# Will this change to a Trainium2 kernel pass its check?

The kernel runs 3 model parts in a row (fnetl, yuan, dsdec) on the 8 cores of one Trainium2 chip. It is written with Tile and Bass and kept as a source tree under src/, which a build step joins into one file. The check builds it, runs it in the instruction-level simulator with the race detector on, and compares the outputs with a reference. The source before the change passes.

## The change

~~~diff
--- a/src/common/plan.py
+++ b/src/common/plan.py
@@ -149,8 +149,8 @@
     "Y2T": ("W8", 0, (128, 8, 24, 2), bf),
     "SG3": ("W9", 0, (128, 6, 24), bf),
     "GT3": ("W2", 0, (128, 2, 6, 24), f32),
-    "FR0": ("F", 0, (128, 8, 192), bf),
-    "FR1": ("F", 3072, (128, 8, 192), bf),
+    "FR0": ("B", 0, (128, 8, 192), bf),
+    "FR1": ("B", 3072, (128, 8, 192), bf),
     "FS0": ("W9", 576, (128, 8, 24), bf),
     "FS1": ("W9", 960, (128, 8, 24), bf),
     "HID3": ("W9", 1344, (128, 6, 24), bf),
--- a/src/dsdec/stage_attend.py
+++ b/src/dsdec/stage_attend.py
@@ -32,21 +32,22 @@
     return kit.pe.tick(ins)
 def new_score(kit):
     nc, a, pe = kit.nc, kit.arena, kit.pe
-    for b in range(MINE):
-        for k in range(KC + 1):
+    for k in range(KC + 1):
+        for b in range(MINE):
             rows = 128 if k < KC else 64
             out = a.bank(2, 1)[32 * b : 32 * b + 32, :]
             ins = nc.tensor.matmul(out, a["QP"][:rows, k, b, :], a["LNT"][:rows, k, b : b + 1], start=k == 0, stop=k == KC)
     return pe.tick(ins)
-def softmax(kit, counts):
+def maximum(kit, i, count):
+    kit.pe.hold(kit.nc.vector, count)
+    bank = kit.arena.bank(i, 512 if i < 2 else 1, rows=ROWS)
+    kit.dve.tick(kit.nc.vector.tensor_reduce(kit.arena["STAT"][:ROWS, 16 + i : 17 + i], bank, AX.X, ALU.max))
+def softmax(kit):
     nc, a, pe, act, dve = kit.nc, kit.arena, kit.pe, kit.act, kit.dve
     stat = a["STAT"]
     top, total = stat[:ROWS, 16:19], stat[:ROWS, 24:27]
     low, whole, rate = (stat[:ROWS, 32 + j : 33 + j] for j in range(3))
     banks = [a.bank(0, 512, rows=ROWS), a.bank(1, 512, rows=ROWS), a.bank(2, 1, rows=ROWS)]
-    for i, bank in enumerate(banks):
-        pe.hold(nc.vector, counts[i])
-        dve.tick(nc.vector.tensor_reduce(top[:, i : i + 1], bank, AX.X, ALU.max))
     dve.chain()
     dve.hold(nc.scalar, dve.tick(nc.vector.tensor_reduce(low, top, AX.X, ALU.max, negate=True)))
     done = []
@@ -99,19 +100,26 @@
         made = new_token.key_column(kit, 7)
         for line, count in placed:
             line.hold(nc.tensor, count)
-        counts = [scores(kit, 0)]
+        s.ends(pe, a["GQ"])
+        counts = [scores(kit, half) for half in range(2)]
+        s.ends(pe, *a.get(*(f"{name}{b}" for name in ("LATT", "ROTT") for b in range(MINE))))
+        pe.hold(nc.gpsimd, counts[1])
+        kit.pool.chain()
+        for part in range(2):
+            kit.pool.tick(nc.gpsimd.memset(a[f"FR{part}"][:], 0.0))
+        s.ends(kit.pool, *a.get("FR0", "FR1"))
+        maximum(kit, 0, counts[0])
         turned = new_token.turned(kit, made, 7, 3)
-        counts.append(scores(kit, 1))
+        maximum(kit, 1, counts[1])
         dve.hold(nc.tensor, turned)
-        counts.append(new_score(kit))
-        done, fresh, rate = softmax(kit, counts)
+        maximum(kit, 2, new_score(kit))
+        done, fresh, rate = softmax(kit)
         pe.hold(nc.scalar, context(kit, done, fresh))
         dve.hold(nc.scalar)
         act.tick(nc.scalar.mul(a["CTX"][:ROWS, :], a.bank(6, 512, rows=ROWS), rate))
         s.ends(act, a["CTX"])
         s.last()
-        s.ends(pe, *a.get(*(f"{name}{b}" for name in ("LATT", "ROTT") for b in range(MINE))))
-        s.ends(pe, *a.get("QP", "GQ", "CB", "LNB", "M3", "KT", "LNT", "PR", "PD", "PRT", "LAT0", "LAT1", "LAT2"))
+        s.ends(pe, *a.get("QP", "CB", "LNB", "M3", "KT", "LNT", "PR", "PD", "PRT", "LAT0", "LAT1", "LAT2"))
         s.ends(act, *a.get("QP", "DR", "STAT", "EPS", "PR", "PRT"))
         s.ends(dve, *a.get("QP", "KT", "LNB", "GCR", "LNT", "STAT", "PR", "PD", "PRT", "CB"))
         s.ends_all(pe, act, dve)
--- a/src/dsdec/stage_out.py
+++ b/src/dsdec/stage_out.py
@@ -5,9 +5,6 @@
     nc, a, pe, act, dve = kit.nc, kit.arena, kit.pe, kit.act, kit.dve
     with kit.section("dsdec_out") as s:
         kit.stream.feed(until="WD3:0", after=(kit.pool, kit.pool.tick(nc.gpsimd.nop())))
-        nc.vector.memset(a["FR0"][:], 0.0)
-        dve.tick(nc.vector.memset(a["FR1"][:], 0.0))
-        s.ends(dve, *a.get("FR0", "FR1"))
         turned = a.bank(2, 2 * KC * B, dtype=mybir.dt.bfloat16).rearrange("p (h k t) -> p h k t", h=2, k=KC)
         for head in range(2):
             for k in range(KC):
--- a/src/fnetl/stage_ffn.py
+++ b/src/fnetl/stage_ffn.py
@@ -8,6 +8,7 @@
 ALL = 8 * HALF
 BIAS_BANK = 7
 EVEN_BANKS, AHEAD = (5, 6, 7, 0, 1, 2, 3, 4), 6
+FIRST_FOLDS = 4
 def residual(kit):
     nc, a, dve, pool = kit.nc, kit.arena, kit.dve, kit.pool
     both = a["STAT"][:, 0:KD]
@@ -101,11 +102,10 @@
 def even_down(kit):
     a, pe, act, dve = kit.arena, kit.pe, kit.act, kit.dve
     with kit.section("fnetl_even_down") as s:
-        folds = FoldHalves(kit, ("WQ", range(KD)))
-        folds.steps(2)
-        down(kit, s, EVEN, EVEN_BANKS, made=AHEAD, meanwhile=lambda m: folds.steps(2))
+        down(kit, s, EVEN, EVEN_BANKS, made=AHEAD)
         kit.stream.feed(until="LAT2", after=(pe, 1))
         s.ends_all(pe, act, dve)
+        FoldHalves(kit, ("WQ", range(FIRST_FOLDS, KD))).steps(KD)
         s.last()
         s.ends(pe, *a.get("H1", "WD1"))
         s.ends(act, *a.get("WQ", "FOLD", "YGA"))
--- a/src/fnetl/stage_norm.py
+++ b/src/fnetl/stage_norm.py
@@ -4,6 +4,7 @@
 from src.fnetl import stage_ffn
 from src.fnetl.config import EVEN, HALF, KD, ODD, ROWS, part_of
 from src.yuan import enter
+from src.yuan.prepare import FoldHalves
 HALVES = (slice(0, 4 * HALF), slice(4 * HALF, 8 * HALF))
 def summed(kit, s, part, place, banks):
     for h, bank in enumerate(banks):
@@ -17,11 +18,15 @@
         count, rate = norm.centered(kit, full, banks, sums, vec(kit, "fnetl_g_b0"), tokens=HALF, meanwhile=lambda: stage_ffn.even_down_ahead(kit, 0, 4))
         act.hold(nc.vector, count)
         dve.chain()
-        enter.run(kit, s, a["CV"][:, :, :HALF], rate, a.bank(4, HALF), lambda: stage_ffn.even_down_ahead(kit, 4, stage_ffn.AHEAD))
+        folds = FoldHalves(kit, ("WQ", range(stage_ffn.FIRST_FOLDS)))
+        def meanwhile():
+            stage_ffn.even_down_ahead(kit, 4, stage_ffn.AHEAD)
+            folds.steps(stage_ffn.FIRST_FOLDS)
+        enter.run(kit, s, a["CV"][:, :, :HALF], rate, a.bank(4, HALF), meanwhile)
         s.last()
         s.ends(pe, *a.get("CB", "IDF", "X1R", "VB", "SQ", "SQ2", "ONES_B", "H1", "WD1"))
-        s.ends(act, *a.get("VB", "VS", "CV", "SQ", "LNR", "Y0T", "EPS", "SQ2"))
-        s.ends(dve, *a.get("VB", "VS", "CV", "LNR", "Y0T", "VECB"))
+        s.ends(act, *a.get("VB", "VS", "CV", "SQ", "LNR", "Y0T", "EPS", "SQ2", "WQ", "FOLD", "YGA"))
+        s.ends(dve, *a.get("VB", "VS", "CV", "LNR", "Y0T", "VECB", "WQ", "FOLD", "YGA"))
         s.ends_all(pe, act, dve)
 def even(kit):
     nc, a, pe, act, dve = kit.nc, kit.arena, kit.pe, kit.act, kit.dve
--- a/src/schedule.py
+++ b/src/schedule.py
@@ -65,15 +65,16 @@
         exchange.start(sums[1])
         exchange.arrive()
         stage_norm.even(kit)
-        yuan_norm.first(kit)
+        yuan_norm.run(kit, 0)
         exchange.start(inputs[0])
         stage_norm.even_scaled(kit)
         stage_cache.turn(kit, 2, (4, 7, 5, 6))
-        stage_norm.rows(kit, 3)
-        yuan_norm.second(kit)
-        exchange.start(inputs[1], gather(a["LNR"][:, 80:120], a["RATE"][:]))
+        stage_norm.rows(kit, 0)
+        yuan_norm.run(kit, 1)
+        exchange.start(inputs[1])
         exchange.arrive(1)
-        yuan_ffn.first(kit)
+        yuan_ffn.first(kit, lambda s: yuan_norm.rates(kit, s))
+        exchange.start(gather(a["LNR"][:, 80:120], a["RATE"][:]))
         exchange.arrive()
     send(rows_to_root(kit, 0, a["Y0R"][:80, :], lambda rows: rows))
     store(kit, kit.nc.gpsimd, 0)
@@ -90,12 +91,13 @@
     stage_cache.turn(kit, 1, (1, 2, 3, 6, 7))
     stage_attend.run(kit)
     kit.tc.no_sync_barrier()
-    send(*(scatter_rows(a["CTX"][32 * b : 32 * b + 16, :], a["GC"][8 * b : 8 * b + 8]) for b in range(3)))
-    stage_out.run(kit)
+    contexts = [scatter_rows(a["CTX"][32 * b : 32 * b + 16, :], a["GC"][8 * b : 8 * b + 8]) for b in range(3)]
     rows = rows_to_root(kit, 1, a["Y1R"][:], lambda rows: rows.rearrange("t (h f) -> (t h) f", h=2))
     sums = [to_root(flat(a[f"FS{h}"]), a[f"FR{h}"][:], lambda r, h=h: a[f"FR{h}"][:, r, :], own=False) for h in range(2)]
     products = [gather(flat(a[f"OS{h}"]), a[f"GO{h}"][:]) for h in range(2)]
-    with kit.exchange.over(*a.get("GO0", "GO1"), rows.dst, *(part.dst for part in sums)):
+    with kit.exchange.over(*(part.dst for part in (*contexts, *products, rows, *sums))):
+        send(*contexts)
+        stage_out.run(kit)
         kit.exchange.start(*products)
         stage_finish.run(kit)
         send(rows)
--- a/src/yuan/enter.py
+++ b/src/yuan/enter.py
@@ -16,8 +16,9 @@
     s.at(dve.sem, sent, [a["ZR"]])
     dve.hold(nc.scalar, made)
     act.hold(nc.tensor, act.tick(nc.scalar.activation(squares, z, ACTF.Square)))
-    pe.hold(nc.scalar, pe.tick(norm.column_sum(kit, total, squares)))
+    summed = pe.tick(norm.column_sum(kit, total, squares))
     meanwhile()
+    pe.hold(nc.scalar, summed)
     norm.inverse_rms(kit, total, ROWS, 1024, place=a["LNZ"])
     s.ends(act, a["LNZ"])
 
--- a/src/yuan/stage_ffn.py
+++ b/src/yuan/stage_ffn.py
@@ -3,7 +3,7 @@
 from src.common.layout import cols
 from src.yuan.config import FT, KD, LATE, ROWS, T
 SILU, MULT = mybir.ActivationFunctionType.Silu, mybir.AluOpType.mult
-BANKS = ((0, 1), (2, 3), (4, 5), (6, 7))
+BANKS = ((4, 5), (6, 7), (0, 1), (2, 3))
 SHORT = FT[-1][1]
 def outputs(kit, m):
     count, up_from = FT[m][1], 64 if FT[m][1] <= 64 else 0
@@ -21,18 +21,21 @@
                     start=quarter == 0 and k == 0, stop=quarter == 3 and k == at + per - 1,
                 )
     return ins
-def first(kit):
+def first(kit, meanwhile):
     pe = kit.pe
     with kit.section("yuan_ffn_first") as s:
         for m in range(4):
             ins = products(kit, m, 0, 1)
             if m == 0:
                 pe.hold(kit.nc.sync, pe.tick(ins))
+                uses = meanwhile(s)
         pe.hold(kit.nc.gpsimd, pe.tick(ins))
         kit.pool.tick(kit.nc.gpsimd.nop())
         s.last()
         s.ends(pe, *kit.arena.get("IN0", "GATE0", "UP0"))
-        s.ends_all(pe)
+        for line, names in uses.items():
+            s.ends(line, *kit.arena.get(*names))
+        s.ends_all(*uses)
 def run(kit, aside):
     nc, a, pe, act, dve = kit.nc, kit.arena, kit.pe, kit.act, kit.dve
     with kit.section("yuan_ffn") as s:
@@ -83,7 +86,7 @@
             s.ends(dve, a[f"P24{part}"])
         dve.hold(nc.tensor, made[2])
         kit.stream.hold(nc.tensor, "WDN")
-        evacuate.by_receiver(kit, s, KD, (4, 5, 6, 7, 0, 1, 2, 3), product, per_part=8, tokens=ROWS, after_part=last_rows)
+        evacuate.by_receiver(kit, s, KD, (0, 1, 2, 3, 4, 5, 6, 7), product, per_part=8, tokens=ROWS, after_part=last_rows)
         s.last()
         s.ends(pe, *a.get("HID", "WDN"))
         s.ends(act, a["SG"])
--- a/src/yuan/stage_norm.py
+++ b/src/yuan/stage_norm.py
@@ -3,42 +3,30 @@
 from src.common.constants import LAST, vec
 from src.yuan.config import D, KZ, LATE, ROWS
 ACTF, ALU = mybir.ActivationFunctionType, mybir.AluOpType
-TOTAL = 2
-def half(kit, s, part):
+BANKS, TOTAL = (2, 3), 1
+def run(kit, part):
     nc, a, pe, act, dve = kit.nc, kit.arena, kit.pe, kit.act, kit.dve
-    fold.start(kit, part, a["ZR"][:])
-    full, m = fold.receive(kit, s, f"SUM{part}", part), slice(KZ * part, KZ * part + KZ)
-    bank = a.bank(part, 320).rearrange("p (m t) -> p m t", m=KZ)
-    pe.hold(nc.vector, full)
-    scaled = dve.tick(nc.vector.tensor_tensor(a[f"H2T{part}"][:], bank, norm.along(vec(kit, "yuan_g_m", KZ * part, KZ), ROWS), ALU.mult))
-    s.ends(dve, a[f"H2T{part}"])
-    dve.hold(nc.scalar, scaled)
-    squared = act.tick(nc.scalar.activation(a["SQ2"][:, m, :], bank, ACTF.Square))
-    act.hold(nc.vector, squared)
-    dve.tick(nc.vector.tensor_copy(a["X2"][:, m, :], bank))
-    act.hold(nc.tensor, squared)
-    return norm.column_sum(kit, a.bank(TOTAL, ROWS), a["SQ2"][:, m, :], first=part == 0, last=part == 1)
-def first(kit):
-    a, pe, act, dve = kit.arena, kit.pe, kit.act, kit.dve
-    with kit.section("yuan_norm_first") as s:
-        pe.tick(half(kit, s, 0))
+    with kit.section(f"yuan_norm{part}") as s:
+        fold.start(kit, BANKS[part], a["ZR"][:])
+        full, m = fold.receive(kit, s, f"SUM{part}", BANKS[part]), slice(KZ * part, KZ * part + KZ)
+        bank = a.bank(BANKS[part], 320).rearrange("p (m t) -> p m t", m=KZ)
+        pe.hold(nc.vector, full)
+        scaled = dve.tick(nc.vector.tensor_tensor(a[f"H2T{part}"][:], bank, norm.along(vec(kit, "yuan_g_m", KZ * part, KZ), ROWS), ALU.mult))
+        s.ends(dve, a[f"H2T{part}"])
+        dve.hold(nc.scalar, scaled)
+        act.hold(nc.vector, act.tick(nc.scalar.activation(a["SQ2"][:, m, :], bank, ACTF.Square)))
+        dve.tick(nc.vector.tensor_copy(a["X2"][:, m, :], bank))
         s.last()
-        s.ends(pe, *a.get("ZR", "SQ2", "ONES_B", "CB"))
+        s.ends(pe, *a.get("ZR", "CB"))
         s.ends(act, a["SQ2"])
         s.ends(dve, *a.get("X2", "VECB"))
         s.ends_all(pe, act, dve)
-def second(kit):
+def rates(kit, s):
     nc, a, pe, act, dve = kit.nc, kit.arena, kit.pe, kit.act, kit.dve
-    with kit.section("yuan_norm") as s:
-        pe.hold(nc.scalar, pe.tick(half(kit, s, 1)))
-        norm.inverse_rms(kit, a.bank(TOTAL, ROWS), ROWS, D)
-        s.ends(act, a["LNR"])
-        nc.scalar.preload_act_table(ACTF.Silu)
-        dve.chain()
-        dve.tick(nc.vector.tensor_scalar_mul(a["XM"][:], a["X2"][:, :, LATE:], a["MASKS"][:, LAST : LAST + 1]))
-        s.last()
-        s.ends(pe, *a.get("ZR", "SQ2", "ONES_B", "CB"))
-        s.ends(act, *a.get("SQ2", "EPS"))
-        s.ends(dve, *a.get("XM", "MASKS", "X2", "VECB"))
-        s.ends_all(pe, act, dve)
+    pe.hold(nc.scalar, pe.tick(norm.column_sum(kit, a.bank(TOTAL, ROWS), a["SQ2"][:])))
+    norm.inverse_rms(kit, a.bank(TOTAL, ROWS), ROWS, D)
+    s.ends(act, a["LNR"])
+    nc.scalar.preload_act_table(ACTF.Silu)
+    dve.tick(nc.vector.tensor_scalar_mul(a["XM"][:], a["X2"][:, :, LATE:], a["MASKS"][:, LAST : LAST + 1]))
+    return {pe: ("SQ2", "ONES_B"), act: ("EPS",), dve: ("XM", "MASKS", "X2")}
 
~~~

## Review

The diff moves FR0 and FR1 from region F to region B in src/common/plan.py and reorders tiles across several sections. Which tiles share regions B, F, W2, W9 and with what byte offsets, so that the new neighbours of FR0 and FR1 can be named?

~~~text
$ cat -n src/common/plan.py | sed -n '1,80p'
1	from concourse import mybir
2	bf, f32 = mybir.dt.bfloat16, mybir.dt.float32
3	REGIONS = {
4	    "K": 7552,
5	    "A": 44032,
6	    "B": 32768,
7	    "C": 24576,
8	    "D": 16384,
9	    "F": 27648,
10	    "H": 12288,
11	    "OUT": 10240,
12	    "IN": 10240,
13	    "W1": 2560,
14	    "W2": 6144,
15	    "W6": 4864,
16	    "W7": 1280,
17	    "W8": 1280,
18	    "W9": 1664,
19	    "W11": 4096,
20	    "W12": 768,
21	    "W13": 1920,
22	    "W14": 2304,
23	}
24	PLACES = {
25	    "CB": ("K", 0, (128, 444), bf),
26	    "ONES_B": ("K", 1280, (128, 128), bf),
27	    "IDF": ("K", 1536, (128, 128), f32),
28	    "VECB": ("K", 2048, (128, 108), bf),
29	    "YGA": ("K", 2272, (128, 16), f32),
30	    "EPS": ("K", 2336, (128, 1), f32),
31	    "TURN3": ("K", 2368, (128, 2), bf),
32	    "COS2": ("K", 2400, (128, 320), bf),
33	    "SIN2": ("K", 3040, (128, 320), bf),
34	    "M3": ("K", 3680, (128, 128), bf),
35	    "STAT": ("K", 4064, (128, 64), f32),
36	    "LNR": ("K", 4320, (128, 160), f32),
37	    "GCR": ("K", 4960, (3, 512), bf),
38	    "QP": ("K", 5984, (128, 5, 3, 32), bf),
39	    "IMW": ("K", 6944, (128, 2, 128), bf),
40	    "MASKS": ("K", 7488, (128, 3), f32),
41	    "X": ("A", 0, (128, 5, 512), bf),
42	    "CD": ("A", 5120, (128, 4, 1024), bf),
43	    "SD": ("A", 13312, (128, 4, 1024), bf),
44	    "CT": ("A", 21504, (80, 2, 2, 640), bf),
45	    "X1R": ("C", 0, (128, 2, 8, 40), f32),
46	    "CTT": ("A", 26624, (128, 5, 320), bf),
47	    "PT": ("A", 29824, (128, 4, 2, 160), bf),
48	    "XH": ("A", 32384, (80, 2, 512), bf),
49	    "PS": ("A", 34432, (128, 2, 8, 80), bf),
50	    "PX": ("W8", 0, (128, 8, 80), bf),
51	    "TABF": ("C", 8768, (128, 316), f32),
52	    "VECR": ("C", 10816, (128, 128), bf),
53	    "CSN": ("C", 11584, (80, 2, 4, 64), bf),
54	    "Y0R": ("W11", 2048, (128, 1024), bf),
55	    "H1": ("C", 12800, (128, 4, 640), bf),
56	    "WU1": ("D", 0, (128, 8, 512), bf),
57	    "WD1": ("D", 8192, (128, 4, 1024), bf),
58	    "FOLD": ("H", 0, (128, 4, 256), bf),
59	    "VS": ("W1", 0, (128, 8, 80), f32),
60	    "CV": ("W2", 0, (128, 8, 80), f32),
61	    "SQ": ("W2", 2560, (128, 8, 80), bf),
62	    "X1B0": ("W2", 3840, (128, 8, 40), bf),
63	    "X1B1": ("W2", 4480, (128, 8, 40), bf),
64	    "VB": ("W7", 0, (128, 8, 80), bf),
65	    "Y0T": ("W8", 0, (128, 8, 80), bf),
66	    "SUME": ("C", 17920, (128, 8, 320), bf),
67	    "CVE": ("C", 7680, (128, 8, 40), f32),
68	    "SQE": ("C", 8960, (128, 8, 40), bf),
69	    "VBE": ("C", 9600, (128, 8, 40), bf),
70	    "VSE": ("C", 10240, (128, 8, 40), f32),
71	    "SUM0": ("H", 2048, (128, 8, 320), bf),
72	    "SUM1": ("H", 7168, (128, 8, 320), bf),
73	    "OUT0": ("OUT", 0, (128, 8, 320), bf),
74	    "OUT1": ("OUT", 5120, (128, 8, 320), bf),
75	    "IN0": ("IN", 0, (128, 8, 320), bf),
76	    "IN1": ("IN", 5120, (128, 8, 320), bf),
77	    "GATE0": ("A", 0, (128, 8, 688), bf),
78	    "UP0": ("A", 11008, (128, 8, 688), bf),
79	    "GATE1": ("A", 22016, (128, 8, 688), bf),
80	    "UP1": ("A", 33024, (128, 8, 688), bf),
~~~

These lines show region B is 32768 bytes and list places for K, A, C, D, H, OUT, IN and some of the W regions, but no tile of B yet. Which tiles lie in B at bytes 0 to 6144 (FR0 at 0, FR1 at 3072, each 8 x 192 bf16) and what does the rest of the table place in B and F?

~~~text
$ cat -n src/common/plan.py | sed -n '81,160p'
81	    "WQ": ("B", 0, (128, 16, 256), bf),
82	    "WK": ("B", 8192, (128, 16, 256), bf),
83	    "WV": ("B", 16384, (128, 16, 256), bf),
84	    "WO": ("B", 24576, (128, 2, 2048), bf),
85	    "WDN": ("C", 0, (128, 6, 2048), bf),
86	    "ZR": ("W12", 0, (128, 8, 40), bf),
87	    "LNZ": ("K", 4960, (128, 80), f32),
88	    "RATEZ": ("W9", 0, (128, 8, 40), f32),
89	    "CRS": ("W1", 0, (128, 2, 320), f32),
90	    "GZ": ("C", 2560, (128, 8, 320), bf),
91	    "GZC": ("C", 7680, (128, 8, 320), bf),
92	    "PTT": ("D", 0, (128, 2, 3, 320), bf),
93	    "V": ("D", 3840, (128, 3, 256), bf),
94	    "P": ("D", 5376, (128, 2, 3, 320), bf),
95	    "QK": ("D", 9216, (128, 4, 320), bf),
96	    "AB0": ("D", 11776, (128, 2, 2, 320), bf),
97	    "AB1": ("W6", 0, (128, 2, 2, 320), bf),
98	    "MIX": ("D", 14336, (128, 2, 320), bf),
99	    "X2": ("W1", 0, (128, 16, 40), f32),
100	    "GT": ("W2", 0, (128, 2, 2, 320), bf),
101	    "RATE": ("W7", 0, (128, 8, 40), f32),
102	    "SQ2": ("W2", 2560, (128, 16, 40), bf),
103	    "H2T0": ("W2", 3840, (128, 8, 40), bf),
104	    "H2T1": ("W2", 4480, (128, 8, 40), bf),
105	    "HID": ("W6", 0, (128, 6, 320), bf),
106	    "SG": ("W9", 0, (128, 2, 320), bf),
107	    "Y1T": ("W8", 0, (128, 8, 40, 2), bf),
108	    "Y1R": ("W11", 0, (80, 1024), bf),
109	    "XM": ("W11", 0, (128, 16, 24), bf),
110	    "P240": ("W7", 0, (128, 8, 24), bf),
111	    "P241": ("W7", 384, (128, 8, 24), bf),
112	    "WG3": ("A", 0, (128, 16, 684), bf),
113	    "WU3": ("A", 21888, (128, 16, 684), bf),
114	    "LATT0": ("B", 0, (128, 4, 1024), bf),
115	    "LATT1": ("B", 8192, (128, 4, 1024), bf),
116	    "LATT2": ("B", 16384, (128, 4, 1024), bf),
117	    "ROTT0": ("B", 24576, (128, 1024), bf),
118	    "ROTT1": ("B", 26624, (128, 1024), bf),
119	    "ROTT2": ("B", 28672, (128, 1024), bf),
120	    "WQ3": ("D", 0, (128, 16, 384), bf),
121	    "WKV": ("W14", 0, (128, 16, 72), bf),
122	    "LAT0": ("F", 0, (128, 8, 512), bf),
123	    "LAT1": ("F", 8192, (128, 8, 512), bf),
124	    "LAT2": ("F", 16384, (128, 8, 512), bf),
125	    "ROT0": ("F", 24576, (128, 8, 64), bf),
126	    "ROT1": ("F", 25600, (128, 8, 64), bf),
127	    "ROT2": ("F", 26624, (128, 8, 64), bf),
128	    "WUK": ("H", 0, (128, 4, 256), bf),
129	    "WUV": ("H", 2048, (128, 4, 256), bf),
130	    "WUKT": ("B", 30720, (128, 2, 512), bf),
131	    "WO3": ("H", 4096, (128, 2, 2048), bf),
132	    "GX0": ("W2", 0, (128, 8, 192), bf),
133	    "GX1": ("W2", 3072, (128, 8, 192), bf),
134	    "X3T": ("W12", 0, (128, 16, 24), bf),
135	    "GO0": ("OUT", 0, (128, 8, 192), bf),
136	    "GO1": ("OUT", 3072, (128, 8, 192), bf),
137	    "SQQ": ("W9", 0, (128, 16, 24), bf),
138	    "HQ0": ("W9", 768, (128, 8, 24), bf),
139	    "HQ1": ("W9", 1152, (128, 8, 24), bf),
140	    "X4": ("W1", 0, (128, 16, 24), f32),
141	    "DR": ("W2", 0, (128, 576), f32),
142	    "SQ3": ("W2", 2560, (128, 16, 24), bf),
143	    "H3T": ("W2", 3840, (128, 16, 24), bf),
144	    "PR": ("W6", 0, (128, 1040), bf),
145	    "PRT": ("W6", 2080, (128, 9, 96), bf),
146	    "CTX": ("W6", 3808, (128, 512), bf),
147	    "OS0": ("W7", 0, (128, 8, 24), bf),
148	    "OS1": ("W7", 384, (128, 8, 24), bf),
149	    "Y2T": ("W8", 0, (128, 8, 24, 2), bf),
150	    "SG3": ("W9", 0, (128, 6, 24), bf),
151	    "GT3": ("W2", 0, (128, 2, 6, 24), f32),
152	    "FR0": ("F", 0, (128, 8, 192), bf),
153	    "FR1": ("F", 3072, (128, 8, 192), bf),
154	    "FS0": ("W9", 576, (128, 8, 24), bf),
155	    "FS1": ("W9", 960, (128, 8, 24), bf),
156	    "HID3": ("W9", 1344, (128, 6, 24), bf),
157	    "Y2R0": ("W11", 0, (48, 512), bf),
158	    "Y2R1": ("W11", 2048, (48, 512), bf),
159	    "QS": ("OUT", 0, (24, 1224), bf),
160	    "GQ": ("OUT", 2464, (24, 1224), bf),
~~~

FR0 and FR1 now fall inside LATT0, which holds B bytes 0 to 8192, instead of LAT0 in F; GQ at OUT 2464 overlaps GO0 and GO1; SQ2 lies in W2 behind GT. Which engine reads LATT0 last in src/dsdec/stage_attend.py, and which count does the new gpsimd memset wait for?

~~~text
$ cat -n src/dsdec/stage_attend.py | sed -n '1,80p'
1	from concourse import mybir
2	from src.common.constants import BLOCKS
3	from src.dsdec import new_token
4	from src.dsdec.config import B, HEAD_ROW, KC, MINE, TILES
5	ACTF, ALU, AX, BF = mybir.ActivationFunctionType, mybir.AluOpType, mybir.AxisListType, mybir.dt.bfloat16
6	ROWS = 96
7	def place_queries(kit, banks):
8	    nc, a, pe, act, dve = kit.nc, kit.arena, kit.pe, kit.act, kit.dve
9	    out = []
10	    for head in range(2):
11	        turned = a.bank(banks[head], (KC + 1) * B, dtype=BF).rearrange("p (k t) -> p k t", t=B)
12	        for k in range(KC + 1):
13	            rows = 128 if k < KC else 64
14	            first = HEAD_ROW * head + 128 * k
15	            ins = nc.tensor.transpose(turned[:rows, k, :], a["GQ"][:, first : first + rows], a["CB"][:B, :B])
16	        line, engine = (act, nc.scalar) if head else (dve, nc.vector)
17	        copy = nc.scalar.copy if head else nc.vector.tensor_copy
18	        pe.hold(engine, pe.tick(ins))
19	        place = a["QP"][:, :, :, 0:16].rearrange("p k b (r h) -> p k b r h", h=2)[:, :, :, :, head]
20	        copy(place[:, 0:KC], turned[:, 0:KC, :].rearrange("p k (b r) -> p k b r", b=MINE))
21	        last = copy(place[:64, KC], turned[:64, KC, :].rearrange("p (b r) -> p b r", b=MINE))
22	        out.append((line, line.tick(last)))
23	    return out
24	def scores(kit, half):
25	    nc, a = kit.nc, kit.arena
26	    cols = slice(512 * half, 512 * half + 512)
27	    for k in range(KC + 1):
28	        for b in range(MINE):
29	            q, keys = (a["QP"][:, k, b, :], a[f"LATT{b}"][:, k, cols]) if k < KC else (a["QP"][:64, k, b, :], a[f"ROTT{b}"][:64, cols])
30	            out = a.bank(half, 512)[32 * b : 32 * b + 32, :]
31	            ins = nc.tensor.matmul(out, q, keys, start=k == 0, stop=k == KC)
32	    return kit.pe.tick(ins)
33	def new_score(kit):
34	    nc, a, pe = kit.nc, kit.arena, kit.pe
35	    for b in range(MINE):
36	        for k in range(KC + 1):
37	            rows = 128 if k < KC else 64
38	            out = a.bank(2, 1)[32 * b : 32 * b + 32, :]
39	            ins = nc.tensor.matmul(out, a["QP"][:rows, k, b, :], a["LNT"][:rows, k, b : b + 1], start=k == 0, stop=k == KC)
40	    return pe.tick(ins)
41	def softmax(kit, counts):
42	    nc, a, pe, act, dve = kit.nc, kit.arena, kit.pe, kit.act, kit.dve
43	    stat = a["STAT"]
44	    top, total = stat[:ROWS, 16:19], stat[:ROWS, 24:27]
45	    low, whole, rate = (stat[:ROWS, 32 + j : 33 + j] for j in range(3))
46	    banks = [a.bank(0, 512, rows=ROWS), a.bank(1, 512, rows=ROWS), a.bank(2, 1, rows=ROWS)]
47	    for i, bank in enumerate(banks):
48	        pe.hold(nc.vector, counts[i])
49	        dve.tick(nc.vector.tensor_reduce(top[:, i : i + 1], bank, AX.X, ALU.max))
50	    dve.chain()
51	    dve.hold(nc.scalar, dve.tick(nc.vector.tensor_reduce(low, top, AX.X, ALU.max, negate=True)))
52	    done = []
53	    for i, bank in enumerate(banks):
54	        cols = slice(512 * i, 512 * i + 512) if i < 2 else slice(1024, 1025)
55	        ins = nc.scalar.activation(a["PR"][:ROWS, cols], bank, ACTF.Exp, bias=low, accum_out=total[:, i : i + 1])
56	        done.append(act.tick(ins))
57	    act.hold(nc.vector, done[2])
58	    dve.tick(nc.vector.tensor_reduce(whole, total, AX.X, ALU.add))
59	    dve.chain()
60	    dve.tick(nc.vector.reciprocal(rate, whole))
61	    fresh = dve.tick(nc.vector.tensor_scalar_mul(a["PD"][:ROWS, :], a["CB"][:ROWS, BLOCKS : BLOCKS + 3], a["PR"][:ROWS, 1024:1025]))
62	    return done, fresh, rate
63	def context(kit, done, fresh):
64	    nc, a, pe, act, dve = kit.nc, kit.arena, kit.pe, kit.act, kit.dve
65	    ident, prt = a["CB"], a["PRT"]
66	    moved = []
67	    for half in range(2):
68	        act.hold(nc.tensor, done[half])
69	        turned = a.bank(3 + half, 4 * ROWS, dtype=BF)
70	        for t in range(4):
71	            at = 128 * (4 * half + t)
72	            ins = nc.tensor.transpose(turned[:, ROWS * t : ROWS * t + ROWS], a["PR"][:ROWS, at : at + 128], ident[:ROWS, :ROWS])
73	        line, engine = (act, nc.scalar) if half else (dve, nc.vector)
74	        copy = nc.scalar.copy if half else nc.vector.tensor_copy
75	        pe.hold(engine, pe.tick(ins))
76	        moved.append((line, line.tick(copy(prt[:, 4 * half : 4 * half + 4, :].rearrange("p t r -> p (t r)"), turned))))
77	    dve.hold(nc.tensor, fresh)
78	    last = a.bank(5, ROWS, rows=MINE, dtype=BF)
79	    pe.hold(nc.vector, pe.tick(nc.tensor.transpose(last, a["PD"][:ROWS, :], ident[:ROWS, :ROWS])))
80	    moved.append((dve, dve.tick(nc.vector.tensor_copy(prt[:MINE, TILES, :], last))))
~~~

Lines 24 to 32 show that PE reads LATT0 in scores; the first 80 lines did not show the memset wait or the end of the section. In the diff, rates in src/yuan/stage_norm.py puts column_sum and inverse_rms on bank 1 while the ffn products now use banks (0, 1) for the third group. Where are inverse_rms, column_sum, bank, products and outputs defined, and where is inverse_rms called?

~~~text
$ grep -rnE 'def (inverse_rms|column_sum|bank|products|outputs|hold|chain|tick|section|ends|ends_all|last|over|at)\b|inverse_rms\(|^FT\b|^ROWS\b|^LATE\b' src
src/common/norm.py:4:def over(ap, blocks):
src/common/norm.py:8:def column_sum(kit, total, src, *, first=True, last=True):
src/common/norm.py:13:def inverse_rms(kit, total, tokens, width, rows=128, place=None):
src/common/norm.py:53:    return inverse_rms(kit, sums[1], tokens, width, place=rates)
src/common/section.py:13:    def ends(self, line, *tensors):
src/common/section.py:15:    def ends_all(self, *lines):
src/common/section.py:18:    def at(self, sem, value, tensors):
src/common/section.py:20:    def last(self):
src/common/kit.py:19:    def section(self, name):
src/common/arena.py:30:    def bank(self, i, cols, *, rows=128, at=0, dtype=mybir.dt.float32):
src/common/lines.py:6:    def tick(self, instruction):
src/common/lines.py:10:    def hold(self, engine, count=None):
src/common/lines.py:12:    def chain(self):
src/common/stream.py:54:    def hold(self, engine, *keys):
src/common/constants.py:12:ROWS = 0
src/common/exchange.py:32:    def over(self, *outs, rooted=False):
src/fnetl/config.py:2:ROWS = T // 8
src/dsdec/config.py:8:FT = [(128 * m, min(128, HID - 128 * m)) for m in range(6)]
src/dsdec/stage_ffn.py:37:                known, rate = norm.inverse_rms(kit, a.bank(5, B), B, D)
src/dsdec/stage_attend.py:6:ROWS = 96
src/dsdec/stage_queries.py:25:    def products(self, part, *js):
src/dsdec/stage_queries.py:75:        known, rate = norm.inverse_rms(kit, q.total, B, D)
src/yuan/config.py:2:ROWS = T // 8
src/yuan/config.py:7:FT = [(128 * m, min(128, HID - 128 * m)) for m in range(6)]
src/yuan/config.py:9:LATE = 16
src/yuan/stage_ffn.py:8:def outputs(kit, m):
src/yuan/stage_ffn.py:12:def products(kit, m, *quarters):
src/yuan/enter.py:21:    norm.inverse_rms(kit, total, ROWS, 1024, place=a["LNZ"])
src/yuan/stage_norm.py:34:        norm.inverse_rms(kit, a.bank(TOTAL, ROWS), ROWS, D)
~~~

The grep shows inverse_rms at src/common/norm.py line 13, column_sum at line 8, outputs and products at src/yuan/stage_ffn.py lines 8 and 12. Which bank does the third group of products write, is any hold placed on nc.tensor between the groups of first, and which section follows with reads of IN0, IN1 and RATE?

~~~text
$ cat -n src/yuan/stage_ffn.py | sed -n '1,80p'
1	from concourse import mybir
2	from src.common import evacuate, norm
3	from src.common.layout import cols
4	from src.yuan.config import FT, KD, LATE, ROWS, T
5	SILU, MULT = mybir.ActivationFunctionType.Silu, mybir.AluOpType.mult
6	BANKS = ((0, 1), (2, 3), (4, 5), (6, 7))
7	SHORT = FT[-1][1]
8	def outputs(kit, m):
9	    count, up_from = FT[m][1], 64 if FT[m][1] <= 64 else 0
10	    gate, up = (kit.arena.bank(bank, T) for bank in BANKS[m % 4])
11	    return gate[:count, :], up[up_from : up_from + count, :]
12	def products(kit, m, *quarters):
13	    a, (first, count), per = kit.arena, FT[m], KD // 4
14	    for quarter in quarters:
15	        half, at = quarter // 2, per * (quarter % 2)
16	        got = a[f"IN{half}"][:].rearrange("p r (k t) -> p r k t", k=KD // 2)
17	        for k in range(at, at + per):
18	            for out, name in zip(outputs(kit, m), ("GATE", "UP")):
19	                ins = kit.nc.tensor.matmul(
20	                    out, a[f"{name}{half}"][:, k, first : first + count], got[:, :, k, :],
21	                    start=quarter == 0 and k == 0, stop=quarter == 3 and k == at + per - 1,
22	                )
23	    return ins
24	def first(kit):
25	    pe = kit.pe
26	    with kit.section("yuan_ffn_first") as s:
27	        for m in range(4):
28	            ins = products(kit, m, 0, 1)
29	            if m == 0:
30	                pe.hold(kit.nc.sync, pe.tick(ins))
31	        pe.hold(kit.nc.gpsimd, pe.tick(ins))
32	        kit.pool.tick(kit.nc.gpsimd.nop())
33	        s.last()
34	        s.ends(pe, *kit.arena.get("IN0", "GATE0", "UP0"))
35	        s.ends_all(pe)
36	def run(kit, aside):
37	    nc, a, pe, act, dve = kit.nc, kit.arena, kit.pe, kit.act, kit.dve
38	    with kit.section("yuan_ffn") as s:
39	        made = []
40	        kit.stream.aside(nc.scalar, aside, 0)
41	        kit.stream.feed(until="GCR")
42	        kit.stream.hold(nc.tensor, "GATE1:0", "UP1:0")
43	        for m in range(4):
44	            products(kit, m, 2)
45	        kit.stream.hold(nc.tensor, "GATE1:1", "UP1:1")
46	        for m, (_, count) in enumerate(FT):
47	            if m >= 4:
48	                dve.hold(nc.tensor, made[m - 4])
49	                products(kit, m, 0, 1, 2)
50	            full = pe.tick(products(kit, m, 3))
51	            (gate, up), scaled, gated = outputs(kit, m), a["GT"][:count, m % 2], a["SG"][:count, m % 2, :]
52	            pe.hold(nc.vector, full)
53	            rate = a["RATE"][:count].rearrange("p r t -> p (r t)")
54	            over = dve.tick(nc.vector.tensor_tensor(scaled[:, 0, :], gate, rate, MULT))
55	            dve.tick(nc.vector.tensor_tensor(scaled[:, 1, :], up, rate, MULT))
56	            dve.hold(nc.scalar, over)
57	            act.hold(nc.vector, act.tick(nc.scalar.activation(gated, scaled[:, 0, :], SILU)))
58	            dve.chain()
59	            if m == len(FT) - 1:
60	                nc.vector.tensor_tensor(a["HID"][64 : 64 + count, m, :], gated, scaled[:, 1, :], MULT)
61	            made.append(dve.tick(nc.vector.tensor_tensor(a["HID"][:count, m, :], gated, scaled[:, 1, :], MULT)))
62	        s.ends(act, a["GT"])
63	        s.ends(dve, *a.get("GT", "RATE"))
64	        s.ends(pe, *a.get("IN0", "IN1", "GATE0", "UP0", "GATE1", "UP1"))
65	        nc.scalar.preload_act_table_set(norm.TABLES)
66	        def product(blocks, outs):
67	            for m, out in zip(blocks, outs):
68	                for k in range(len(FT) - 1):
69	                    if m == 0:
70	                        dve.hold(nc.tensor, made[k])
71	                    nc.tensor.matmul(out, a["WDN"][:, k, cols(m)], a["HID"][:, k, :], start=k == 0, stop=False)
72	            if blocks[0] == 0:
73	                dve.hold(nc.tensor, made[-1])
74	            return [
75	                nc.tensor.matmul(out, a["WDN"][half, len(FT) - 1, cols(m)], a["HID"][half, len(FT) - 1, :], start=False, stop=True)
76	                for half, m, out in zip((slice(0, SHORT), slice(64, 64 + SHORT)), blocks, outs)
77	            ]
78	        def last_rows(part):
79	            act.hold(nc.vector)
80	            dve.chain()
~~~

The grep shows inverse_rms at src/common/norm.py line 13 and column_sum at line 8, and src/yuan/enter.py line 21 calls the former. Which engines read the total in its bank inside inverse_rms, and does that function make PE wait for the read before PE can write the bank again?

~~~text
$ cat -n src/common/norm.py | sed -n '1,55p'
1	from concourse import mybir
2	ACTF, ALU = mybir.ActivationFunctionType, mybir.AluOpType
3	TABLES = "natural_log_exp_and_others"
4	def over(ap, blocks):
5	    return ap.unsqueeze(1).to_broadcast([ap.shape[0], blocks, ap.shape[1]])
6	def along(ap, tokens):
7	    return ap.unsqueeze(2).to_broadcast([ap.shape[0], ap.shape[1], tokens])
8	def column_sum(kit, total, src, *, first=True, last=True):
9	    blocks = src.shape[1]
10	    for m in range(blocks):
11	        ins = kit.nc.tensor.matmul(total, kit.arena["ONES_B"][:], src[:, m, :], start=first and m == 0, stop=last and m == blocks - 1)
12	    return ins
13	def inverse_rms(kit, total, tokens, width, rows=128, place=None):
14	    nc, act, lnr = kit.nc, kit.act, place or kit.arena["LNR"]
15	    second = lnr.shape[1] // 2
16	    log, rate = lnr[:rows, :tokens], lnr[:rows, second : second + tokens]
17	    act.tick(nc.scalar.activation(log, total, ACTF.Ln, bias=kit.arena["EPS"][:rows], scale=1.0 / width))
18	    act.chain()
19	    return act.tick(nc.scalar.activation(rate, log, ACTF.Exp, scale=-0.5)), rate
20	def centered(kit, full, banks, sums, gain, *, tokens, width=1024, places=("VB", "VS", "CV", "SQ"), rates=None, meanwhile=None):
21	    nc, a, pe, act, dve = kit.nc, kit.arena, kit.pe, kit.act, kit.dve
22	    vb, vs, cv, sq = a.get(*places)
23	    half = lambda t, h: t[:, 4 * h : 4 * h + 4, :tokens]
24	    def out(line, copy, to, h):
25	        step = 4 // len(banks[h])
26	        for i, bank in enumerate(banks[h]):
27	            at = 4 * h + step * i
28	            ins = copy(to[:, at : at + step, :tokens], bank.rearrange("p (m t) -> p m t", m=step))
29	        return line.tick(ins)
30	    pe.hold(nc.scalar, full[0])
31	    low = out(act, nc.scalar.copy, vb, 0)
32	    moved = out(act, nc.scalar.copy, vs, 0)
33	    pe.hold(nc.vector, full[1])
34	    high = out(dve, nc.vector.tensor_copy, vb, 1)
35	    out(dve, nc.vector.tensor_copy, vs, 1)
36	    act.hold(nc.tensor, low)
37	    column_sum(kit, sums[0], half(vb, 0), last=False)
38	    dve.hold(nc.tensor, high)
39	    pe.hold(nc.vector, pe.tick(column_sum(kit, sums[0], half(vb, 1), first=False)))
40	    act.hold(nc.vector, moved)
41	    dve.chain()
42	    for h in range(2):
43	        minus = nc.vector.scalar_tensor_tensor(half(cv, h), over(sums[0], 4), -1.0 / width, half(vs, h), ALU.mult, ALU.add)
44	        dve.hold(nc.scalar, dve.tick(minus))
45	        act.hold(nc.tensor, act.tick(nc.scalar.activation(half(sq, h), half(cv, h), ACTF.Square)))
46	        ins = column_sum(kit, sums[1], half(sq, h), first=h == 0, last=h == 1)
47	    pe.hold(nc.scalar, pe.tick(ins))
48	    if meanwhile:
49	        meanwhile()
50	    for h in range(2):
51	        act.hold(nc.vector, act.n - 1 + h)
52	        dve.tick(nc.vector.tensor_tensor(half(cv, h), half(cv, h), along(gain[:, 4 * h : 4 * h + 4], tokens), ALU.mult))
53	    return inverse_rms(kit, sums[1], tokens, width, place=rates)
~~~

Products of m 2 write BANKS[2], which the diff makes (0, 1); inverse_rms lines 17 to 19 read the total on nc.scalar and put no hold on nc.tensor. No hold on nc.tensor shows between the groups of first. Does arena.bank hand out raw PSUM addresses, or a Tile tile whose accesses the scheduler itself would order?

~~~text
$ cat -n src/common/arena.py | sed -n '1,50p'
1	from concourse import mybir
2	from src.common.plan import PLACES, REGIONS
3	BANK = 512
4	SIZE = {mybir.dt.bfloat16: 2, mybir.dt.float32: 4}
5	class Arena:
6	    def __init__(self, nc):
7	        self.nc, self.placed = nc, {}
8	        total = sum(REGIONS.values())
9	        nc.alloc_sbuf_tensor("arena", [128, total], mybir.dt.uint8, align_bytes=64)
10	        base = nc.sbuf_base - total
11	        self.start = {}
12	        for name, size in REGIONS.items():
13	            self.start[name] = base
14	            base += size
15	        self.touched = set()
16	        self.used = set()
17	        self.banks = [nc.alloc_psum_tensor(f"bank{i}", [128, BANK], mybir.dt.float32) for i in range(8)]
18	    def __getitem__(self, name):
19	        self.used.add(name)
20	        if name not in self.placed:
21	            region, offset, shape, dtype = PLACES[name]
22	            size = SIZE[dtype]
23	            for n in shape[1:]:
24	                size *= n
25	            assert offset + size <= REGIONS[region], (name, offset + size, REGIONS[region])
26	            self.placed[name] = self.nc.alloc_sbuf_tensor_at(name, list(shape), dtype, offset=self.start[region] + offset)
27	        return self.placed[name]
28	    def get(self, *names):
29	        return [self[name] for name in names]
30	    def bank(self, i, cols, *, rows=128, at=0, dtype=mybir.dt.float32):
31	        self.touched.add(i)
32	        whole = self.banks[i][:]
33	        return (whole if dtype == mybir.dt.float32 else whole.bitcast(dtype))[:rows, at : at + cols]
~~~

The diff calls ends, ends_all and last, which the grep put in src/common/section.py lines 13 to 20; it put section in src/common/kit.py line 19. Does a section order accesses inside itself automatically, or does it only state where uses end so that orders inside come from the hold calls alone?

~~~text
$ cat -n src/common/section.py | sed -n '1,60p'
1	class Section:
2	    def __init__(self, kit, name):
3	        self.kit, self.done = kit, {}
4	        self.guard = kit.tc.tile_critical(name=name, done=self.done)
5	    def __enter__(self):
6	        for line in self.kit.lines:
7	            line.n = 0
8	        self.kit.arena.touched.clear()
9	        self.kit.arena.used.clear()
10	        self.kit.stream.enter(self)
11	        self.guard.__enter__()
12	        return self
13	    def ends(self, line, *tensors):
14	        self.at(line.sem, line.n, tensors)
15	    def ends_all(self, *lines):
16	        for line in lines:
17	            self.ends(line, *(self.kit.arena.banks[i] for i in sorted(self.kit.arena.touched)))
18	    def at(self, sem, value, tensors):
19	        self.done.setdefault((sem, value), []).extend(t[:] for t in tensors)
20	    def last(self):
21	        for line in self.kit.lines:
22	            if line.n:
23	                line.chain()
24	                line.tick(line.engine.nop())
25	                self.at(line.sem, line.n, ())
26	    def __exit__(self, *exc):
27	        self.kit.stream.close()
28	        listed = {t.name for tensors in self.done.values() for t in tensors}
29	        missing = {name for name in self.kit.arena.used if self.kit.arena.placed[name].name not in listed}
30	        assert exc[0] or not missing, f"done= leaves out {sorted(missing)}: the section would drain"
31	        for line in self.kit.lines:
32	            assert exc[0] or not line.n or (line.sem, line.n) in self.done, "last() is missing"
33	        return self.guard.__exit__(*exc)
~~~

The grep put tick, hold and chain in src/common/lines.py at lines 6 to 12, and rates uses pe.hold(nc.scalar) after its column_sum. Which engine does a hold make wait, and does a tick or a chain add any wait on PE for the scalar engine's read of bank 1?

~~~text
$ cat -n src/common/lines.py | sed -n '1,40p'
1	class Line:
2	    def __init__(self, tc, engine, name):
3	        self.engine = engine
4	        self.sem = tc.alloc_semaphore(f"line_{name}")
5	        self.n = 0
6	    def tick(self, instruction):
7	        instruction.then_inc(self.sem, 1)
8	        self.n += 1
9	        return self.n
10	    def hold(self, engine, count=None):
11	        engine.wait_ge(self.sem, self.n if count is None else count)
12	    def chain(self):
13	        self.engine.wait_ge(self.sem, self.n)
~~~

Section opens tile_critical, arena.bank slices one raw PSUM tensor per bank, and Line.hold makes just the named engine wait, so no line read makes PE wait for Ln on bank 1 before m 2 writes it. Does the race detector judge by semaphore order or by the simulated time of the accesses, and does it cover PSUM?

~~~text
$ grep -rnE 'race.?detect|vector.?clock|happens.?before|[Rr]ace condition|data race' lib/concourse
(library or docs, not printed)
~~~

The grep pointed to lib/concourse/race_detector.pyi, whose line 2 names its Rust source, and to line 332 of sliced_timeline_sim.py, where race detection leaves simulated time unchanged; whether it covers PSUM was not shown. Does race_detector.pyi say how two accesses are judged ordered, by semaphores or by time, and whether PSUM counts?

~~~text
$ cat -n lib/concourse/race_detector.pyi | sed -n '1,60p'
(library or docs, not printed)
~~~

Lines 44 to 49 of race_detector.pyi report a PSUM bank conflict where two engines touch one bank in the same partition quadrant with nothing ordering them, so PSUM counts. The diff also moves the first four FoldHalves steps out of even_down into the function ahead of even in src/fnetl/stage_norm.py, which imports the class from src.yuan.prepare. Which bytes and banks do its steps use, and which hold covers the arrival of WQ?

~~~text
$ cat -n src/yuan/prepare.py | sed -n '1,60p'
1	from concourse import mybir
2	from src.yuan.config import KZ
3	ALU = mybir.AluOpType
4	RING = 4
5	class FoldHalves:
6	    def __init__(self, kit, *pieces):
7	        self.kit, self.todo, self.added = kit, [(place, k) for place, blocks in pieces for k in blocks], []
8	    def steps(self, count):
9	        kit, nc = self.kit, self.kit.nc
10	        for _ in range(min(count, len(self.todo))):
11	            (place, k), n = self.todo.pop(0), len(self.added)
12	            w, high = kit.arena[place], kit.arena["FOLD"][:, n % RING, :]
13	            if k == 0 or n == 0:
14	                kit.stream.hold(nc.scalar, place)
15	            if n >= RING:
16	                kit.dve.hold(nc.scalar, self.added[n - RING])
17	            low, high_gain = (kit.arena["YGA"][:, at : at + 1] for at in (k, k + KZ))
18	            kit.act.hold(nc.vector, kit.act.tick(nc.scalar.mul(high, w[:, k + KZ, :], high_gain)))
19	            self.added.append(kit.dve.tick(nc.vector.scalar_tensor_tensor(w[:, k, :], w[:, k, :], low, high, ALU.mult, ALU.add)))
20	def turn_angles(kit, banks):
21	    nc, a, pe, dve = kit.nc, kit.arena, kit.pe, kit.dve
22	    with kit.section("yuan_angles") as s:
23	        turned = []
24	        for c, bank in enumerate(banks):
25	            out = a.bank(bank, 320)
26	            for i in range(4):
27	                for half in (slice(0, 64), slice(64, 128)):
28	                    ins = nc.tensor.matmul(out[half, 80 * i : 80 * i + 80], a["CSN"][:, c, i, :], a["CB"][:80, :80], start=True, stop=True)
29	            turned.append((out, pe.tick(ins)))
30	        for (out, count), place in zip(turned, a.get("COS2", "SIN2")):
31	            pe.hold(nc.vector, count)
32	            dve.tick(nc.vector.tensor_copy(place[:], out))
33	        s.last()
34	        s.ends(pe, *a.get("CSN", "CB"))
35	        s.ends(dve, *a.get("COS2", "SIN2"))
36	        s.ends_all(pe, dve)
~~~

FoldHalves lines 11 to 19 use WQ, FOLD and YGA in SBUF and no bank; lines 13 and 14 put a stream hold for WQ on nc.scalar at the first step. The feed that loads WQ was not shown, so that remains open. Does the unordered use of bank 1 in the first ffn section decide the result?

## Verdict

1. The change moves the column sum and inverse_rms of yuan_norm into yuan_ffn_first, as rates, called after the m 0 products. TOTAL becomes bank 1 and BANKS becomes ((4, 5), (6, 7), (0, 1), (2, 3)).
2. Before, the column sum ran in two halves, in yuan_norm_first and yuan_norm, and inverse_rms ran in yuan_norm, all on bank 2 and apart from the ffn products; the ends_all of yuan_norm declared its banks for the following section.
3. Now one tile_critical section holds both. PE runs m 0, column_sum into bank 1 (norm.py 8-12), m 1, then m 2. ACT waits for column_sum through pe.hold and reads bank 1 with Ln (norm.py 17).
4. outputs (stage_ffn.py 8-11) gives m 2 the gate in bank 0 and the up product in bank 1, over all 128 partitions and T columns, which take in the columns 0 to 40 that Ln reads. Line.hold (lines.py 10-11) stalls just the named engine. Neither products, first nor rates holds nc.tensor on act, so nothing orders Ln before the m 2 matmuls; the m 1 products give time, not order.
5. race_detector.pyi 44-49 reports two engines in one PSUM bank and quadrant with nothing ordering them. The section opens tile_critical (section.py line 4), so Tile likely adds no wait inside the section.
6. Open: the gpsimd memset of FR0 and FR1 over LATT0 waits for counts[1], after the last score reads (scores 27-32), but later receivers were not read; the WQ feed for FoldHalves and the new exchange order were not read. The bank 1 race weighs most.

Forecast: data race.

## The check

~~~text
tile_stack_fnetl_yuan_dsdec.py: 39 modules, 2092 lines
E   concourse.bass_interp.WorkerRaceCondition: Worker process crashed during simulation: 1 (exit code 1), 2 (exit code 1), 3 (exit code 1), 4 (exit code 1), 5 (exit code 1), 6 (exit code 1), 7 (exit code 1), 8 (exit code 1)
E   Worker 1 raised bass_rust.PsumBankConflict: PSUM bank conflict (core 0): PE WRITE(bank1) and the earlier Activation READ(bank1) both use PSUM bank 1, partitions 0-31, and nothing orders them: the earlier instruction is Activation instruction #113 and engine PE is only synchronized with Activation instructions through #112. Two engines may not access one 2048-byte PSUM bank within the same 32-partition quadrant at the same time, reads included and whether or not their bytes overlap (here partitions 0-127 on Activation and 0-127 on PE): the bank is one single-ported RAM per partition and the hardware does not arbitrate. On trn2 the NEFF runs to completion and NRT reports TRAINIUM_NC_ERROR_TYPE_PSUM_COLLISION (NRT_EXEC_COMPLETED_WITH_ERR, code 1004), a colliding read can return corrupted data and a colliding Activation or DVE write is mostly dropped; measured for every pairing of a PE write, an Activation read or write and a DVE read or write in one block, clean across quadrants and across banks. Order the two with a semaphore wait, or put them on different banks. (neuron-cc's sched
E   Prior Instruction I-1857 : ACT Activation wait:S[line_act]>=107 out=[dt.float32@timed_kernel/LNR_679_set:[[160, 128], [1, 40]]] in=[dt.float32@bank1_set:[[512, 128], [1, 40]], dt.float32@timed_kernel/EPS_160_set:[[1, 128], [1, 1]], 0.00048828125, 0] func=ActivationFunctionType.Ln  update:S[line_act]++1 layer=timed_kernel
E   Current Instruction I-1880 :  PE Matmult out=[dt.float32@bank1_set:[[512, 128], [1, 320]]] in=[dt.bfloat16@timed_kernel/IN0_706_set:[[2560, 128], [320, 8], [1, 40]], dt.bfloat16@timed_kernel/UP0_106_set+256:[[5504, 128], [1, 128]]] start_tensor_calc=True stop_tensor_calc=False tile_size=(128, 128) tile_position=(0, 0)  layer=timed_kernel
E   Prior READ AP: PhysicalAccessPattern(ap=[[512, 128], [1, 40]], offset=0, dtype=dt.float32, dynamic_ap_info=None, memref='bank1', memsetref='bank1_set', shape_register=None, bass_ap=None)
E   Current WRITE AP: PhysicalAccessPattern(ap=[[512, 128], [1, 320]], offset=0, dtype=dt.float32, dynamic_ap_info=None, memref='bank1', memsetref='bank1_set', shape_register=None, bass_ap=None)
E   Prior Instruction Traceback:
E     File "test_sim_stack_fnetl_yuan_dsdec.py", line 1161, in test_tile_stack_fnetl_yuan_dsdec
E       _rtest()
E     File "test_sim_stack_fnetl_yuan_dsdec.py", line 867, in test_tile_stack_fnetl_yuan_dsdec
E       _ret = tile_stack_fnetl_yuan_dsdec_kernel(tc, ins, outs)
E     File "src/main.py:5, in tile_stack_fnetl_yuan_dsdec_kernel
E       schedule__run(tc, ins, outs)
E     File "src/schedule.py:27, in schedule__run
E       schedule__yuan(kit)
E     File "src/schedule.py:76, in schedule__yuan
E       yuan_stage_ffn__first(kit, lambda s: yuan_stage_norm__rates(kit, s))
E     File "src/yuan/stage_ffn.py:31, in yuan_stage_ffn__first
E       uses = meanwhile(s)
E     File "src/schedule.py:76, in <lambda>
E       yuan_stage_ffn__first(kit, lambda s: yuan_stage_norm__rates(kit, s))
E     File "src/yuan/stage_norm.py:27, in yuan_stage_norm__rates
E       common_norm__inverse_rms(kit, a.bank(yuan_stage_norm__TOTAL, yuan_config__ROWS), yuan_config__ROWS, yuan_config__D)
E     File "src/common/norm.py:17, in common_norm__inverse_rms
E       act.tick(nc.scalar.activation(log, total, common_norm__ACTF.Ln, bias=kit.arena["EPS"][:rows], scale=1.0 / width))
E   Current Instruction Traceback:
E     File "test_sim_stack_fnetl_yuan_dsdec.py", line 1161, in test_tile_stack_fnetl_yuan_dsdec
E       _rtest()
E     File "test_sim_stack_fnetl_yuan_dsdec.py", line 867, in test_tile_stack_fnetl_yuan_dsdec
E       _ret = tile_stack_fnetl_yuan_dsdec_kernel(tc, ins, outs)
E     File "src/main.py:5, in tile_stack_fnetl_yuan_dsdec_kernel
E       schedule__run(tc, ins, outs)
E     File "src/schedule.py:27, in schedule__run
E       schedule__yuan(kit)
E     File "src/schedule.py:76, in schedule__yuan
E       yuan_stage_ffn__first(kit, lambda s: yuan_stage_norm__rates(kit, s))
E     File "src/yuan/stage_ffn.py:28, in yuan_stage_ffn__first
E       ins = yuan_stage_ffn__products(kit, m, 0, 1)
E     File "src/yuan/stage_ffn.py:19, in yuan_stage_ffn__products
E       ins = kit.nc.tensor.matmul(
E   (The other workers' errors are in this exception's `raised`, and on stderr.)
1 failed
~~~

## Finding the cause

The run answered the question: bank 1 in the first ffn section decides it, PE WRITE against Activation READ, prior instruction at src/common/norm.py line 17 and current one at src/yuan/stage_ffn.py line 19. The patch makes PE wait for the scalar engine before m 2. Does the check pass with that wait?

The message names a PsumBankConflict: PE WRITE of bank 1 by products (src/yuan/stage_ffn.py line 19) against the Activation READ of bank 1 by Ln (src/common/norm.py line 17), with PE synchronized with Activation up to instruction 112 while the read is 113. The change moved the rates into yuan_ffn_first after m 0 and set TOTAL to bank 1 in src/yuan/stage_norm.py, while BANKS in src/yuan/stage_ffn.py gives banks (0, 1) to m 2. PE issues m 0, column_sum, m 1 and m 2; ACT waits for column_sum, but PE does not wait for the Ln before the m 2 up matmul overwrites bank 1. A hold of nc.tensor on the act line before m 2 orders the read first, and m 1 still runs beside the rates.

~~~diff
--- a/src/yuan/stage_ffn.py
+++ b/src/yuan/stage_ffn.py
@@ -25,6 +25,8 @@
     pe = kit.pe
     with kit.section("yuan_ffn_first") as s:
         for m in range(4):
+            if m == 2:
+                kit.act.hold(kit.nc.tensor)
             ins = products(kit, m, 0, 1)
             if m == 0:
                 pe.hold(kit.nc.sync, pe.tick(ins))
~~~

The PsumBankConflict on bank 1 should go away, because PE waits for both Ln and Exp of the rates before the m 2 matmuls. The check likely passes; the FR0 and FR1 placement over LATT0, the WQ feed and the new exchange order were not fully read, so a second fault there remains possible.

~~~text
tile_stack_fnetl_yuan_dsdec.py: 39 modules, 2094 lines
Relative error of output 0 in the simulator: 3.311e-03
Relative error of output 1 in the simulator: 6.543e-03
Relative error of output 2 in the simulator: 7.509e-03
1 passed
~~~

## Why

The change calls rates inside yuan_ffn_first, after the m 0 products, and sets TOTAL to bank 1 in src/yuan/stage_norm.py, while the new BANKS in src/yuan/stage_ffn.py gives m 2 banks 0 and 1. ACT reads bank 1 with Ln (src/common/norm.py line 17); PE writes it in products, and no wait on PE covered that read. The first run raised PsumBankConflict on this pair: PE was synchronized with Activation through instruction 112, and the read was 113. With act.hold on nc.tensor before m 2 as the sole addition, the check passed.

In these runs, Ln and the m 2 products sharing bank 1 within one section failed without a PE wait for Ln and held with it; the source before passed with Ln reading bank 2 in a section ahead of yuan_ffn_first.

Read before the verdict: src/common/plan.py:1-80, src/common/plan.py:81-160, src/dsdec/stage_attend.py:1-80, src/yuan/stage_ffn.py:1-80, src/common/norm.py:1-55, src/common/arena.py:1-50, src/common/section.py:1-60, src/common/lines.py:1-40, lib/concourse/race_detector.pyi:1-60, src/yuan/prepare.py:1-60.
